# Will this change to a Trainium2 kernel pass its check?

The kernel runs 3 model parts in a row (sana, mpt1b, qwenmoe) on the 8 cores of one Trainium2 chip. It is written with Tile and Bass and kept as a source tree under src/, which a build step joins into one file. The check builds it, runs it in the instruction-level simulator with the race detector on, and compares the outputs with a reference. The source before the change passes.

## The change

~~~diff
--- a/src/sana/order.py
+++ b/src/sana/order.py
@@ -68,16 +68,14 @@
     project.turn_query(k, 2)
     mix.attend(k, 2)
     project.turn_query(k, 3)
-    up.prepare(k)
     mix.turn(k, 2)
     mix.attend(k, 3)
-    up.finish(k)
     mix.turn(k, 3)
     ln_mid.put_means(k)
     next_mid.share_means(k)
 def mlp(k):
     acts.use(k, acts.GELU)
-    pe.warm(k, 26, 5)
+    pe.warm(k, 26, 3)
     out.step(k, 0)
     out.step(k, 1)
     ln_mid.turn(k, 0)
@@ -88,8 +86,10 @@
     out.step(k, 3)
     ln_mid.turn(k, 2)
     out.share(k, 2)
+    up.prepare(k)
     ln_mid.turn(k, 3)
     out.share(k, 3)
+    up.finish(k)
     ln_mid.root(k, 0)
     up.step(k, 0)
     ln_mid.root(k, 1)
~~~

## Review

The diff moves up.prepare and up.finish from the attention function of src/sana/order.py into mlp, and lowers the last argument of pe.warm from 5 to 3. This look reads lines 1 to 80 of order.py to learn which calls stand before and after the two moved calls.

~~~text
$ cat -n src/sana/order.py | sed -n '1,80p'
1	from src.common import acts, consts, exchange, pe, stream
2	from src.mpt1b import alibi
3	from src.mpt1b import ln_mid as next_mid
4	from src.qwenmoe import tables
5	from src.sana import dense, down, ln_in, ln_mid, mix, out, plan, project, state, up
6	def load(k, loads):
7	    exchange.open_doors(k)
8	    consts.fill(k)
9	    plan.clear_chunks(k)
10	    ln_in.load(k, 0, k.nc.scalar)
11	    consts.load_tables(k)
12	    consts.load_vectors(k, 0, k.nc.scalar)
13	    k.core = k.nc.sync.partition_id()
14	    k.head0 = plan.first_column(k.nc.sync, k.core)
15	    k.nc.sync.wait_ge(k.sem("chunks"), 2)
16	    stream.issue(k, loads[0:1])
17	    ln_in.load(k, 1, k.nc.sync)
18	    stream.issue(k, loads[1:2])
19	    k.nc.gpsimd.wait_ge(k.sem("chunks"), 2)
20	    k.nc.gpsimd.wait_ge(stream.filled(k, "sana.wv"), 16 * plan.HEAD_PARTS)
21	    consts.load_vectors(k, 1, k.nc.gpsimd)
22	    dense.load_rows(k)
23	    tables.load(k)
24	    plan.load_rests(k)
25	    for t in (2, 3):
26	        ln_in.load(k, t, k.nc.sync)
27	    stream.issue(k, loads[2:3])
28	    out.load(k)
29	    out.add_bias(k)
30	    stream.issue(k, loads[3:])
31	def attention(k):
32	    acts.use(k, acts.LOG_EXP)
33	    state.clear(k)
34	    ln_mid.clear(k)
35	    up.clear(k)
36	    ln_in.measure(k, 0)
37	    consts.cast_tables(k)
38	    ln_in.normalize(k, 0)
39	    consts.turn_vectors(k, 0)
40	    ln_in.turn(k, 0)
41	    ln_in.measure(k, 1)
42	    pe.warm(k, 20, 1)
43	    for t in range(4):
44	        project.keys(k, t)
45	        if t < 3:
46	            ln_in.normalize(k, t + 1)
47	            ln_in.turn(k, t + 1)
48	        if t == 2:
49	            ln_mid.share_means(k)
50	        if t < 2:
51	            ln_in.measure(k, t + 2)
52	        else:
53	            alibi.load(k, t - 2)
54	        project.values(k, t)
55	    consts.turn_vectors(k, 1)
56	    k.pool.wait_ge(k.sem("door"), 16)
57	    project.query(k, 0)
58	    state.gather(k)
59	    project.query(k, 1)
60	    project.turn_query(k, 0)
61	    mix.attend(k, 0)
62	    project.query(k, 2)
63	    mix.turn(k, 0)
64	    project.turn_query(k, 1)
65	    mix.attend(k, 1)
66	    project.query(k, 3)
67	    mix.turn(k, 1)
68	    project.turn_query(k, 2)
69	    mix.attend(k, 2)
70	    project.turn_query(k, 3)
71	    up.prepare(k)
72	    mix.turn(k, 2)
73	    mix.attend(k, 3)
74	    up.finish(k)
75	    mix.turn(k, 3)
76	    ln_mid.put_means(k)
77	    next_mid.share_means(k)
78	def mlp(k):
79	    acts.use(k, acts.GELU)
80	    pe.warm(k, 26, 5)
~~~

The lines showed attention calling up.clear at 35, up.prepare at 71 and up.finish at 74; the mlp body was cut off after line 80, so its order there remains unread. The import at line 5 points to src/sana/up.py. This look asks what prepare, finish, clear and step read, write, wait on and signal.

~~~text
$ cat -n src/sana/up.py | sed -n '1,80p'
1	from src.common.arena import SIDE
2	from src.common.exchange import wait
3	from src.common.kit import ACT, ALU, P
4	from src.common.outbox import post, turn_out
5	from src.common.pe import chain
6	from src.common.stream import filled
7	from src.sana.config import B_M, B_UP, BIAS, BLOCKS, BROW_PARTS, CHUNKS, COLS, F_UP, UP
8	from src.sana.dense import product
9	from src.sana.plan import COL_PARTS, COL_RESTS
10	def clear(k):
11	    k.nc.vector.memset(k.buf["hidR"][:], 0.0)
12	def prepare(k):
13	    nc, b, w = k.nc, k.buf, k.buf["sana.wup"]
14	    nc.vector.tensor_copy(b["bcol"][:], b["cols"][:, B_M : B_M + CHUNKS]).then_inc(k.sem("bcol"), 1)
15	    nc.tensor.wait_ge(k.sem("bcol"), 1)
16	    nc.tensor.wait_ge(filled(k, "sana.wup"), 16 * COL_PARTS)
17	    nc.tensor.wait_ge(k.sem("rest.sana.wup"), 16 * COL_RESTS)
18	    nc.tensor.wait_ge(k.free[SIDE], BIAS)
19	    bank = k.bank[SIDE][:, 0:COLS]
20	    for j in range(CHUNKS):
21	        g = j % 4
22	        row = b["bcol"][:, j : j + 1].to_broadcast([P, 32])
23	        last = nc.tensor.matmul(bank[32 * g : 32 * g + 32, :], row, w[:, j, :], start=j < 4, stop=j + 4 >= CHUNKS)
24	    last.then_inc(k.full[SIDE], 1)
25	    high, low = b["bpart"][:, 0, :], b["bpart"][:, 1, :]
26	    nc.scalar.wait_ge(k.full[SIDE], BIAS + 1)
27	    nc.scalar.activation(high, bank, ACT.Identity, scale=1 / 32).then_inc(k.sem("up_p"), 1)
28	    nc.vector.wait_ge(k.sem("up_p"), 1)
29	    nc.vector.scalar_tensor_tensor(low, bank, 1 / 32, high, ALU.mult, ALU.subtract).then_inc(k.free[SIDE], 1)
30	def finish(k):
31	    nc, b = k.nc, k.buf
32	    nc.tensor.wait_ge(k.sem("brow"), 16 * BROW_PARTS)
33	    nc.tensor.wait_ge(k.free[SIDE], BIAS + 1)
34	    pairs = [(b["ones"][:, :], b["bpart"][:, j, :]) for j in range(2)]
35	    pairs.append((b["ones"][0:1, :], b["brow"][0:1, B_UP : B_UP + COLS]))
36	    chain(nc, k.bank[SIDE][:, 0:COLS], pairs).then_inc(k.full[SIDE], 1)
37	    nc.scalar.wait_ge(k.full[SIDE], BIAS + 2)
38	    nc.scalar.copy(b["bvec"][:], k.bank[SIDE][:, 0:COLS]).then_inc(k.free[SIDE], 1)
39	def step(k, t):
40	    nc, b, n = k.nc, k.buf, UP + t
41	    wait(k, nc.tensor, "h2", t)
42	    acc = product(k, n, t, "h2T", "sana.wup", COL_PARTS)
43	    ut = b["ut"][:, t % 2, :]
44	    nc.vector.wait_ge(k.sem("mid_p"), t + 1)
45	    if t >= 2:
46	        nc.vector.wait_ge(k.sem("up_h"), t - 1)
47	    nc.vector.wait_ge(k.full[n % 4], n // 4 + 1)
48	    nc.vector.scalar_tensor_tensor(ut, acc, b["midr"][:, t : t + 1], b["bvec"][:], ALU.mult, ALU.add).then_inc(k.free[n % 4], 1)
49	    if t >= 2:
50	        m = F_UP[t - 2]
51	        nc.scalar.wait_ge(k.full[4 + m % 3], m // 3 + 1)
52	    nc.scalar.wait_ge(k.free[n % 4], n // 4 + 1)
53	    nc.scalar.activation(b["hs"][:, t % 2, 0:COLS], ut, ACT.Gelu_apprx_tanh).then_inc(k.sem("up_h"), 1)
54	def turn(k, t):
55	    nc, b = k.nc, k.buf
56	    m = F_UP[t]
57	    nc.tensor.wait_ge(k.sem("up_h"), t + 1)
58	    bank = turn_out(k, m, b["hs"][:, t % 2, :], BLOCKS)
59	    nc.vector.wait_ge(k.full[4 + m % 3], m // 3 + 1)
60	    nc.vector.tensor_copy(b["hidO"][:, t, :], bank[:, 0:256])
61	    nc.vector.tensor_copy(b["hidR"][0:24, t, :], bank[0:24, 256:384]).then_inc(k.free[4 + m % 3], 1)
62	    k.pool.wait_ge(k.free[4 + m % 3], m // 3 + 1)
63	    post(k, b["hidT"], b["hidO"], b["hidR"], "hid", t)
~~~

up.py showed prepare waiting for free[SIDE] to reach BIAS at 18, full[SIDE] BIAS+1 at 26, finish using BIAS+1 and BIAS+2, and bcol read from cols at 14. Hazards opened: other users of the SIDE bank or its counts, and later overwriting of cols, bcol, bpart, brow. The grep asks who else names SIDE, BIAS, those tiles and pe.warm.

~~~text
$ grep -rnE '\bSIDE\b|\bBIAS\b|\bbcol\b|bpart|"brow"|bvec|"cols"|pe\.warm|def warm' src
src/mpt1b/down.py:1:from src.common.arena import SIDE
src/mpt1b/down.py:47:    total = k.bank[SIDE][:, cols]
src/mpt1b/down.py:49:    nc.tensor.wait_ge(k.free[SIDE], REDUCE + piece)
src/mpt1b/down.py:50:    chain(nc, total, [(b["ident"][:, :], b["m.got"][:, i % 2, r, cols]) for r in range(8)]).then_inc(k.full[SIDE], 1)
src/mpt1b/down.py:51:    nc.vector.wait_ge(k.full[SIDE], REDUCE + piece + 1)
src/mpt1b/down.py:52:    nc.vector.tensor_tensor(b["m.ys"][:, i, cols], total, b["m.x1"][:, i, cols], op=ALU.add).then_inc(k.free[SIDE], 1)
src/mpt1b/down.py:53:    k.pool.wait_ge(k.free[SIDE], REDUCE + piece + 1)
src/mpt1b/order.py:7:    pe.warm(k, 24, 5)
src/mpt1b/order.py:9:    pe.warm(k, 20, 5)
src/mpt1b/order.py:26:    pe.warm(k, 12, 8)
src/mpt1b/order.py:32:    pe.warm(k, 8, 8)
src/mpt1b/attend.py:1:from src.common.arena import SIDE
src/mpt1b/attend.py:9:    nc.tensor.wait_ge(k.free[SIDE], TURN + i + 1)
src/mpt1b/qkv.py:2:from src.common.arena import SIDE
src/mpt1b/qkv.py:16:        nc.scalar.wait_ge(k.full[SIDE], TURN + i - 1)
src/mpt1b/qkv.py:34:    nc.tensor.wait_ge(k.free[SIDE], TURN + i)
src/mpt1b/qkv.py:35:    bank = k.bank[SIDE][:].bitcast(BF)
src/mpt1b/qkv.py:36:    flip(nc, bank, [b["m.qk"][:, i % 2, P * g : P * (g + 1)] for g in range(4)], b["ident"]).then_inc(k.full[SIDE], 1)
src/mpt1b/qkv.py:37:    nc.vector.wait_ge(k.full[SIDE], TURN + i + 1)
src/mpt1b/qkv.py:39:    nc.vector.tensor_copy(out, bank[:, 0:512].rearrange("p (g f) -> p g f", g=4)).then_inc(k.free[SIDE], 1)
src/qwenmoe/project.py:1:from src.common.arena import SIDE
src/qwenmoe/project.py:15:    k.nc.sync.wait_ge(k.free[SIDE], REDUCE + 1)
src/qwenmoe/rows.py:1:from src.common.arena import SIDE
src/qwenmoe/rows.py:47:    nc.tensor.wait_ge(k.free[SIDE], SQUARES)
src/qwenmoe/rows.py:48:    total = k.bank[SIDE][:, 0:1]
src/qwenmoe/rows.py:49:    chain(nc, total, [(tables.get(k, "same"), b["q.s2"][:, j : j + 1]) for j in range(2)]).then_inc(k.full[SIDE], 1)
src/qwenmoe/rows.py:50:    nc.vector.wait_ge(k.full[SIDE], SQUARES + 1)
src/qwenmoe/rows.py:51:    nc.vector.tensor_scalar(b["q.ms"][:], total[0:QKV_ROWS], 1.0 / DIM, EPS, ALU.mult, ALU.add).then_inc(k.free[SIDE], 1)
src/qwenmoe/rows.py:52:    k.pool.wait_ge(k.free[SIDE], SQUARES + 1)
src/qwenmoe/rows.py:61:    gain = b["cols"][:, G_A : G_A + CHUNKS].rearrange("p (c g) -> p g c", g=4).unsqueeze(3).to_broadcast([P, 4, 4, GROUP])
src/sana/mix.py:1:from src.common.arena import SIDE
src/sana/mix.py:9:        nc.tensor.wait_ge(k.free[SIDE], STATE + 1)
src/sana/config.py:12:STATE, BIAS, SIDE_END = 2, 3, 5
src/sana/order.py:42:    pe.warm(k, 20, 1)
src/sana/order.py:80:    pe.warm(k, 26, 5)
src/sana/order.py:103:    pe.warm(k, 8, 5)
src/sana/order.py:108:    pe.warm(k, 24, 5)
src/sana/order.py:110:    pe.warm(k, 10, 5)
src/sana/state.py:1:from src.common.arena import SIDE
src/sana/state.py:7:    nc, b, bank = k.nc, k.buf, k.bank[SIDE]
(91 lines in all)
~~~

The grep was cut at 40 of 91 lines; it showed STATE 2 and BIAS 3 in src/sana/config.py:12 and SIDE used in sana by mix.py and state.py, but not all users of the small tiles, nor pe.warm's definition. The changed third argument of pe.warm leads to src/common/pe.py; what does it select, and what orders its writes?

~~~text
$ cat -n src/common/pe.py | sed -n '1,45p'
1	from src.common.arena import SIDE
2	def chain(nc, out, pairs, first=True, close=True):
3	    for i, (lhsT, rhs) in enumerate(pairs):
4	        last = nc.tensor.matmul(out, lhsT, rhs, start=first and i == 0, stop=close and i == len(pairs) - 1)
5	    return last
6	def flip_by_products(nc, bank, blocks, ident):
7	    for j, block in enumerate(blocks):
8	        rows, w = block.shape[0], block.shape[1]
9	        last = nc.tensor.matmul(bank[0:w, 128 * j : 128 * j + rows], block, ident[0:rows, 0:rows], start=True, stop=True)
10	    return last
11	def flip(nc, bank, blocks, ident, pitch=128):
12	    for j, block in enumerate(blocks):
13	        rows, w = block.shape[0], block.shape[1]
14	        last = nc.tensor.transpose(bank[0:w, j * pitch : j * pitch + rows], block, ident[0:rows, 0:rows])
15	    return last
16	def warm(k, n, uses):
17	    k.nc.tensor.wait_ge(k.free[SIDE], uses)
18	    for _ in range(n):
19	        k.nc.tensor.matmul(k.bank[SIDE][:, 0:128], k.buf["ident"][:], k.buf["ident"][:], start=True, stop=True)
~~~

The SIDE hazard hangs on where its counts are set, and the mlp body in src/sana/order.py was cut off after line 80. This look asks which calls stand around the moved prepare and finish, and what follows on the engines up to the end of the block.

~~~text
$ cat -n src/sana/order.py | sed -n '78,125p'
78	def mlp(k):
79	    acts.use(k, acts.GELU)
80	    pe.warm(k, 26, 5)
81	    out.step(k, 0)
82	    out.step(k, 1)
83	    ln_mid.turn(k, 0)
84	    out.share(k, 0)
85	    out.step(k, 2)
86	    ln_mid.turn(k, 1)
87	    out.share(k, 1)
88	    out.step(k, 3)
89	    ln_mid.turn(k, 2)
90	    out.share(k, 2)
91	    ln_mid.turn(k, 3)
92	    out.share(k, 3)
93	    ln_mid.root(k, 0)
94	    up.step(k, 0)
95	    ln_mid.root(k, 1)
96	    up.step(k, 1)
97	    up.turn(k, 0)
98	    ln_mid.root(k, 2)
99	    up.turn(k, 1)
100	    up.step(k, 2)
101	    ln_mid.root(k, 3)
102	    up.turn(k, 2)
103	    pe.warm(k, 8, 5)
104	    up.step(k, 3)
105	    up.turn(k, 3)
106	    alibi.make(k)
107	    acts.use(k, acts.LOG_EXP)
108	    pe.warm(k, 24, 5)
109	    down.step(k, 0)
110	    pe.warm(k, 10, 5)
111	    for t in range(1, 4):
112	        down.step(k, t)
~~~

pe.py:16-19 showed the third argument is a free[SIDE] count waited for before identity products into that bank; order.py:78-112 showed mlp, with ln_mid.turn, out.share and ln_mid.root around the new places. Open hazards: overwritten cols, brow, bcol, bpart or bvec; lost waits on bvec; engine cycles. This grep asks where those tiles lie and who names them.

~~~text
$ grep -rnE 'bcol|bpart|brow|bvec|"cols"|SIDE =|"ones"' src
src/qwenmoe/rows.py:61:    gain = b["cols"][:, G_A : G_A + CHUNKS].rearrange("p (c g) -> p g c", g=4).unsqueeze(3).to_broadcast([P, 4, 4, GROUP])
src/qwenmoe/attend.py:50:        last = nc.tensor.matmul(_part(bank, j, 0, slice(PAST, PAST + 1)), b["q.new"][:, j, :], b["ones"][:, 0:1], start=False, stop=True)
src/sana/state.py:13:        for out, right in ((bank[0:w, 129 * g : 129 * g + w], None), (bank[0:w, 129 * g + 128 : 129 * g + 129], b["ones"][:, 0:1])):
src/sana/plan.py:17:    "brow": ("keep", 1408, (1, BROW), BF),
src/sana/plan.py:32:    "bvec": ("work", 30464, (P, COLS), F32),
src/sana/plan.py:38:    "bcol": ("work", 30208, (P, CHUNKS), BF),
src/sana/plan.py:39:    "bpart": ("work", 31584, (P, 2, COLS), BF),
src/sana/dense.py:14:        nc.tensor.wait_ge(k.sem("brow"), 16 * BROW_PARTS)
src/sana/dense.py:15:        pairs.append((b["ones"][0:1, :], b["brow"][0:1, bias : bias + COLS]))
src/sana/dense.py:20:    row, at = k.buf["brow"], 0
src/sana/dense.py:22:        k.nc.gpsimd.dma_start(out=row[0:1, at : at + COLS], in_=k.ins[name][:].unsqueeze(0)).then_inc(k.sem("brow"), 16)
src/sana/up.py:14:    nc.vector.tensor_copy(b["bcol"][:], b["cols"][:, B_M : B_M + CHUNKS]).then_inc(k.sem("bcol"), 1)
src/sana/up.py:15:    nc.tensor.wait_ge(k.sem("bcol"), 1)
src/sana/up.py:22:        row = b["bcol"][:, j : j + 1].to_broadcast([P, 32])
src/sana/up.py:25:    high, low = b["bpart"][:, 0, :], b["bpart"][:, 1, :]
src/sana/up.py:32:    nc.tensor.wait_ge(k.sem("brow"), 16 * BROW_PARTS)
src/sana/up.py:34:    pairs = [(b["ones"][:, :], b["bpart"][:, j, :]) for j in range(2)]
src/sana/up.py:35:    pairs.append((b["ones"][0:1, :], b["brow"][0:1, B_UP : B_UP + COLS]))
src/sana/up.py:38:    nc.scalar.copy(b["bvec"][:], k.bank[SIDE][:, 0:COLS]).then_inc(k.free[SIDE], 1)
src/sana/up.py:48:    nc.vector.scalar_tensor_tensor(ut, acc, b["midr"][:, t : t + 1], b["bvec"][:], ALU.mult, ALU.add).then_inc(k.free[n % 4], 1)
src/common/arena.py:5:ACC, FLIP, SIDE = (0, 1, 2, 3), (4, 5, 6), 7
src/common/ln_rows.py:46:            gain = b["cols"][0:w, s.gain + c : s.gain + c + 1]
src/common/ln_rows.py:47:            bias = None if s.bias is None else b["cols"][0:w, s.bias + c : s.bias + c + 1]
src/common/consts.py:12:    "ones": ("keep", 256, (P, P), BF),
src/common/consts.py:13:    "cols": ("keep", 512, (P, 120), F32),
src/common/consts.py:31:    nc.vector.memset(b["ones"][:], 1.0)
src/common/consts.py:71:    out = b["cols"][:, FIRST[part] : FIRST[part] + n]
src/common/ln_cols.py:65:        gain = k.buf["cols"][0:w, s.gain + g : s.gain + g + 1]
~~~

SIDE is bank 7, keyed to src/common/arena.py:5; brow lies in keep at 1408 and bcol, bvec and bpart in work at 30208, 30464 and 31584 (src/sana/plan.py:17-39). The memory hazard turns on overlapping tiles. This look at plan.py asks which sana tiles share those work bytes.

~~~text
$ cat -n src/sana/plan.py | sed -n '1,78p'
1	import concourse.bass as bass
2	from src.common.kit import BF, F32, P
3	from src.common.stream import wide
4	from src.sana.config import BROW, CHUNKS, COLS, DIM, HEAD_COLS, ONES, REPEATED, TILES
5	CORE = ("core_a", "core_b", "hbm")
6	SHARDS = {
7	    "sana_w_o": (None, CORE), "sana_b_o": (CORE,), "sana_g_m": (CORE,),
8	    "sana_w_mup": (None, CORE), "sana_b_mup": (CORE,), "sana_w_mdown": (None, CORE), "sana_b_mdown": (CORE,),
9	}
10	BUFFERS = {
11	    "x": ("c", 0, (P, TILES, DIM), BF),
12	    "h": ("a", 0, (P, TILES, CHUNKS, P), BF),
13	    "mixT": ("b", 0, (P, TILES, CHUNKS, P), BF),
14	    "h2T": ("a", 0, (P, TILES, CHUNKS, P), BF),
15	    "hidT": ("b", 0, (P, TILES, CHUNKS, P), BF),
16	    **{f"y0_{t}": ("c", 4480 * t, (P, 8, COLS), BF) for t in range(TILES - 1)},
17	    "brow": ("keep", 1408, (1, BROW), BF),
18	    "bo": ("keep", 2560, (P, COLS), BF),
19	    "xres": ("keep", 4832, (P, TILES, COLS), BF),
20	    "x1": ("keep", 7072, (P, TILES, COLS), F32),
21	    "lnst": ("keep", 11552, (P, TILES, 5, 6), F32),
22	    "lnmv": ("keep", 12032, (P, TILES, 2), F32),
23	    "lntmp": ("keep", 12064, (P, TILES), F32),
24	    "lnr": ("keep", 12096, (P, TILES), F32),
25	    "midst": ("keep", 12128, (P, TILES, 1, 6), F32),
26	    "midgot": ("keep", 12224, (P, TILES, 8, 6), F32),
27	    "midmv": ("keep", 12992, (P, TILES, 2), F32),
28	    "midtmp": ("keep", 13024, (P, TILES), F32),
29	    "midr": ("keep", 13056, (P, TILES), F32),
30	    "midmean": ("keep", 1024, (P, TILES), F32),
31	    "mid0": ("keep", 1056, (P, TILES), F32),
32	    "bvec": ("work", 30464, (P, COLS), F32),
33	    "ut": ("work", 31584, (P, 2, COLS), F32),
34	    "midwg": ("work", 33824, (P, 8, 19), F32),
35	    "midws": ("work", 34432, (P, 19), F32),
36	    "midwm": ("work", 34528, (P, 19), F32),
37	    "midwb": ("work", 34624, (P, 19), F32),
38	    "bcol": ("work", 30208, (P, CHUNKS), BF),
39	    "bpart": ("work", 31584, (P, 2, COLS), BF),
40	    "kt": ("work", 0, (P, TILES, HEAD_COLS), BF),
41	    "vt": ("work", 2304, (P, TILES, HEAD_COLS), BF),
42	    "qs": ("work", 4608, (P, 2, HEAD_COLS), BF),
43	    "qT": ("work", 5760, (P, 3, TILES * P), BF),
44	    "saug": ("work", 8832, (P, 3, 132), BF),
45	    "den": ("work", 9632, (P, 2, 3, 4), F32),
46	    "rec": ("work", 9728, (P, 2, 3, 4), F32),
47	    "ms": ("work", 9824, (P, 2, HEAD_COLS), BF),
48	    "mixO": ("work", 10976, (P, TILES, 256), BF),
49	    "mixR": ("work", 13024, (32, TILES, P), BF),
50	    "zs": ("work", 14048, (P, 2, HEAD_COLS), BF),
51	    "h2O": ("work", 15200, (P, TILES, 256), BF),
52	    "h2R": ("work", 17248, (32, TILES, P), BF),
53	    "hs": ("work", 18272, (P, 2, HEAD_COLS), BF),
54	    "hidO": ("work", 19424, (P, TILES, 256), BF),
55	    "hidR": ("work", 21472, (32, TILES, P), BF),
56	    "ys": ("work", 22496, (P, TILES, COLS), BF),
57	}
58	def out_rows(k, t):
59	    return k.buf[f"y0_{t}"][:] if t < TILES - 1 else k.buf["x"][:, t, :].rearrange("p (r c) -> p r c", r=8)
60	def first_column(engine, core):
61	    first = core * HEAD_COLS - ((core + 1) >> 3) * REPEATED
62	    return engine.snap(first.with_bounds(min_val=0, max_val=DIM - HEAD_COLS))
63	def _heads(k, source, bias):
64	    def parts(slot):
65	        cols = bass.ds(k.head0, HEAD_COLS)
66	        rows = source[0:2176, cols].rearrange("(k p) c -> p k c", p=P)
67	        last = [(slot[0:ONES, 17, :], source[2176:DIM, cols]), (slot[ONES : ONES + 1, 17, :], bias[cols].unsqueeze(0))]
68	        return [(slot[:, 0:17, :], rows), *last]
69	    return parts
70	def clear_chunks(k):
71	    v, b = k.nc.vector, k.buf
72	    for name in ("sana.wk", "sana.wv", "sana.wq"):
73	        v.memset(b[name][ONES:P, 17, :], 0.0)
74	    v.memset(b["sana.wo"][0:REPEATED, 14, :], 0.0)
75	    for name in ("sana.wup", "sana.wdown"):
76	        v.memset(b[name][96:P, 17, :], 0.0)
77	    v.memset(b["h"][ONES:P, :, 17, :], 0.0).then_inc(k.sem("chunks"), 1)
78	    v.wait_ge(k.sem("chunks"), 1)
~~~

In plan.py bpart (31584) lies over ut (31584), bvec starts at 30464 after bcol, and midwg starts at 33824. The vector's ut write at up.py:48 waits for a later PE product; the loss of bvec's order remains open. order.py:87-95 puts sana ln_mid.turn and root around the moved calls; which engine signals mid_p, and what do these calls wait for?

~~~text
$ cat -n src/sana/ln_mid.py | sed -n '1,80p'
1	from src.common import ln_cols
2	from src.common.kit import ALU
3	from src.common.outbox import post
4	from src.common.stream import filled
5	from src.sana.config import BLOCKS, COLS, DIM, F_MID, G_M
6	from src.sana.plan import OUT_PARTS, OUT_RESTS
7	NORM = ln_cols.ColumnNorm("mid", 0, 0, 0, COLS, DIM, F_MID, BLOCKS, G_M)
8	def clear(k):
9	    k.nc.vector.memset(k.buf["h2R"][:], 0.0)
10	def share_means(k):
11	    k.nc.vector.wait_ge(filled(k, "sana.wo"), 16 * OUT_PARTS)
12	    k.nc.vector.wait_ge(k.sem("rest.sana.wo"), 16 * OUT_RESTS)
13	    k.nc.vector.wait_ge(k.sem("bo"), 16)
14	    ln_cols.share_means(k, NORM, "sana.wo", "bo")
15	def put_means(k):
16	    b = k.buf
17	    ln_cols.put_means(k, NORM, "sana.wo")
18	    bias = b["midwm"][:, 18:19]
19	    k.nc.vector.tensor_scalar(b["mid0"][:], b["lnmv"][:, :, 0], bias, None, ALU.add).then_inc(k.sem("mid_0"), 1)
20	def turn(k, t):
21	    b = k.buf
22	    ln_cols.turn(k, NORM, t, b["zs"], b["h2O"][:, t, :], b["h2R"][0 : BLOCKS[2], t, :])
23	    post(k, b["h2T"], b["h2O"], b["h2R"], "h2", t)
24	def root(k, t):
25	    ln_cols.root(k, NORM, t)
~~~

sana ln_mid.py did not itself show mid_p's signaller or the waits: turn, root and put_means pass to src/common/ln_cols.py with NORM, and turn then posts on h2. This look at ln_cols.py asks which engines run these and what stands on vector and scalar ahead of the moved calls.

~~~text
$ cat -n src/common/ln_cols.py | sed -n '12,91p'
12	    means: int
13	    cols: int
14	    width: int
15	    flips: tuple
16	    blocks: tuple
17	    gain: int
18	def share_means(k, s, weight, rows=None):
19	    nc, b, sem = k.nc, k.buf, k.sem("mid_w")
20	    sums, chunks = b[s.tag + "ws"], b[weight].shape[1]
21	    nc.vector.tensor_reduce(sums[:, 0:chunks], b[weight][:, :, 0 : s.cols], AX.X, ALU.add).then_inc(sem, 1)
22	    if rows is not None:
23	        nc.vector.tensor_reduce(sums[:, chunks : chunks + 1], b[rows][:], AX.X, ALU.add).then_inc(sem, 1)
24	    k.pool.wait_ge(sem, s.sums + (1 if rows is None else 2))
25	    gather_rows(k, b[s.tag + "wg"][:], sums[:], arrival(k, s.tag + "w", 0))
26	def put_means(k, s, weight):
27	    nc, b, sem = k.nc, k.buf, k.sem("mid_m")
28	    mean, back, w = b[s.tag + "wm"], b[s.tag + "wb"], b[weight]
29	    chunks = w.shape[1]
30	    high, low = w[:, :, s.cols], w[:, :, s.cols + 1]
31	    nc.vector.wait_ge(arrival(k, s.tag + "w", 0), 16)
32	    nc.vector.tensor_reduce(back[:], b[s.tag + "wg"][:].rearrange("p r c -> p c r"), AX.X, ALU.add).then_inc(sem, 1)
33	    nc.vector.wait_ge(sem, s.means + 1)
34	    nc.vector.tensor_scalar(mean[:], back[:], 1.0 / s.width, None, ALU.mult).then_inc(sem, 1)
35	    nc.vector.wait_ge(sem, s.means + 2)
36	    nc.vector.tensor_copy(high, mean[:, 0:chunks]).then_inc(sem, 1)
37	    nc.vector.wait_ge(sem, s.means + 3)
38	    nc.vector.tensor_copy(back[:, 0:chunks], high).then_inc(sem, 1)
39	    nc.vector.wait_ge(sem, s.means + 4)
40	    nc.vector.tensor_tensor(low, mean[:, 0:chunks], back[:, 0:chunks], op=ALU.subtract).then_inc(sem, 1)
41	def center(k, s, i, n, acc, before, first, x1, z):
42	    nc, b = k.nc, k.buf
43	    mean = b[s.tag + "mean"][:, i : i + 1]
44	    nc.vector.wait_ge(k.full[n % 4], n // 4 + 1)
45	    nc.vector.tensor_reduce(mean, acc[:, s.cols : s.cols + 2], AX.X, ALU.add).then_inc(k.sem("mid_c"), 1)
46	    nc.vector.tensor_tensor(x1, acc[:, 0 : s.cols], before, op=ALU.add).then_inc(k.free[n % 4], 1)
47	    if i >= 2:
48	        m = s.flips[i - 2]
49	        nc.vector.wait_ge(k.full[4 + m % 3], m // 3 + 1)
50	    nc.vector.wait_ge(k.sem("mid_c"), s.tiles + i + 1)
51	    nc.vector.wait_ge(k.free[n % 4], n // 4 + 1)
52	    nc.vector.tensor_scalar(z[:, i % 2, 0 : s.cols], x1, mean, first, ALU.subtract, ALU.subtract).then_inc(k.sem("mid_z"), 1)
53	def share(k, s, i, x1):
54	    nc, b, sem = k.nc, k.buf, k.sem("mid_s")
55	    stats(nc, b[s.tag + "st"][:, i], x1, s.cols).then_inc(sem, 1)
56	    k.pool.wait_ge(sem, s.tiles + i + 1)
57	    gather_rows(k, b[s.tag + "got"][:, i], b[s.tag + "st"][:, i, 0, :], arrival(k, s.tag, i))
58	def turn(k, s, i, z, main, rest=None):
59	    nc, m = k.nc, s.flips[i]
60	    nc.tensor.wait_ge(k.sem("mid_z"), s.tiles + i + 1)
61	    bank = turn_out(k, m, z[:, i % 2, :], s.blocks)
62	    nc.scalar.wait_ge(k.full[4 + m % 3], m // 3 + 1)
63	    for g, w in enumerate(s.blocks):
64	        out = main[:, 128 * g : 128 * g + 128] if g < 2 else rest
65	        gain = k.buf["cols"][0:w, s.gain + g : s.gain + g + 1]
66	        last = nc.scalar.activation(out, bank[0:w, 128 * g : 128 * g + 128], ACT.Identity, scale=gain)
67	    last.then_inc(k.free[4 + m % 3], 1)
68	    k.pool.wait_ge(k.free[4 + m % 3], m // 3 + 1)
69	def root(k, s, i):
70	    nc, b, v = k.nc, k.buf, k.sem("mid_v")
71	    mv, square = b[s.tag + "mv"], b[s.tag + "tmp"][:, i : i + 1]
72	    nc.vector.wait_ge(arrival(k, s.tag, i), 16)
73	    nc.vector.bn_aggr(mv[:, i, :], b[s.tag + "got"][:, i].rearrange("p r s -> p (r s)")).then_inc(v, 1)
74	    nc.vector.wait_ge(v, 2 * (s.tiles + i) + 1)
75	    nc.vector.tensor_scalar(square, mv[:, i, 1:2], EPS[0], None, ALU.add).then_inc(v, 1)
76	    k.pool.wait_ge(v, 2 * (s.tiles + i) + 2)
77	    inverse_root_on_pool(k, b[s.tag + "r"][:, i : i + 1], square).then_inc(k.sem("mid_p"), 1)
~~~

ln_cols.py showed mid_p raised at the end of root by inverse_root_on_pool, after pool waits for mid_v, while turn on scalar raises flip counts. The old pe.warm count of 5 equals BIAS + 2, the scalar copy of bvec's release at up.py:38. This look asks whether product in src/sana/dense.py, imported at up.py:8, waits on anything after that copy.

~~~text
$ cat -n src/sana/dense.py | sed -n '1,40p'
1	from src.common.kit import P
2	from src.common.pe import chain
3	from src.common.stream import filled
4	from src.sana.config import BROW_PARTS, CHUNKS, COLS
5	from src.sana.plan import COL_RESTS, OUT_RESTS
6	def product(k, n, t, source, weight, parts, bias=None, repeated=False):
7	    nc, b = k.nc, k.buf
8	    x, w = b[source], b[weight]
9	    nc.tensor.wait_ge(filled(k, weight), 16 * parts)
10	    nc.tensor.wait_ge(k.sem("rest." + weight), 16 * (OUT_RESTS if repeated else COL_RESTS))
11	    nc.tensor.wait_ge(k.free[n % 4], n // 4)
12	    pairs = [(x[:, t, c, :], w[:, c, :]) for c in range(CHUNKS)]
13	    if bias is not None:
14	        nc.tensor.wait_ge(k.sem("brow"), 16 * BROW_PARTS)
15	        pairs.append((b["ones"][0:1, :], b["brow"][0:1, bias : bias + COLS]))
16	    acc = k.bank[n % 4][:, 0 : w.shape[2]]
17	    chain(nc, acc, pairs).then_inc(k.full[n % 4], 1)
18	    return acc
19	def load_rows(k):
20	    row, at = k.buf["brow"], 0
21	    for name in ("sana_b_mup", "sana_b_mdown"):
22	        k.nc.gpsimd.dma_start(out=row[0:1, at : at + COLS], in_=k.ins[name][:].unsqueeze(0)).then_inc(k.sem("brow"), 16)
23	        at += COLS
24	    source = k.ins["sana_b_o"][:].unsqueeze(0).to_broadcast([P, COLS])
25	    k.nc.gpsimd.dma_start(out=k.buf["bo"][:], in_=source).then_inc(k.sem("bo"), 16)
~~~

product in dense.py:9-17 waits for weights and free[n % 4]; no line there waits on SIDE. Still open: another wait on free[SIDE] that reaches BIAS + 2, a tile tracker that adds order, or extra waits in post, wait or the pool root. This grep asks for every free[SIDE] wait, the allocation calls, and those definitions.

~~~text
$ grep -rnE 'wait_ge\(k\.free\[(SIDE|7)\]|TileContext|tile_pool|\.tile\(|alloc_|sbuf_tensor|SIDE_END|def inverse_root_on_pool|def wait\b|def post\b|def turn_out|critical|def use\b' src
src/mpt1b/down.py:49:    nc.tensor.wait_ge(k.free[SIDE], REDUCE + piece)
src/mpt1b/down.py:53:    k.pool.wait_ge(k.free[SIDE], REDUCE + piece + 1)
src/mpt1b/config.py:13:TURN, REDUCE, SIDE_END = 5, 9, 13
src/mpt1b/attend.py:9:    nc.tensor.wait_ge(k.free[SIDE], TURN + i + 1)
src/mpt1b/qkv.py:34:    nc.tensor.wait_ge(k.free[SIDE], TURN + i)
src/qwenmoe/tables.py:7:    eye = np.tile(np.eye(PAIRS).reshape(1, -1), (P, 1))
src/qwenmoe/tables.py:8:    pick = np.tile(np.eye(TOKENS, GROUP), (P // TOKENS, 1))
src/qwenmoe/tables.py:9:    same = np.tile(np.pad(np.eye(TOKENS), ((0, GROUP - TOKENS),) * 2), (P // GROUP,) * 2)
src/qwenmoe/project.py:15:    k.nc.sync.wait_ge(k.free[SIDE], REDUCE + 1)
src/qwenmoe/rows.py:47:    nc.tensor.wait_ge(k.free[SIDE], SQUARES)
src/qwenmoe/rows.py:52:    k.pool.wait_ge(k.free[SIDE], SQUARES + 1)
src/sana/mix.py:9:        nc.tensor.wait_ge(k.free[SIDE], STATE + 1)
src/sana/config.py:12:STATE, BIAS, SIDE_END = 2, 3, 5
src/sana/state.py:10:    nc.tensor.wait_ge(k.free[SIDE], STATE)
src/sana/ln_in.py:19:            engine.wait_ge(k.free[SIDE], 1)
src/sana/up.py:18:    nc.tensor.wait_ge(k.free[SIDE], BIAS)
src/sana/up.py:33:    nc.tensor.wait_ge(k.free[SIDE], BIAS + 1)
src/common/acts.py:3:def use(k, tables):
src/common/norm.py:10:def inverse_root_on_pool(k, out, square):
src/common/section.py:13:    with k.tc.tile_critical(name=name, done=done):
src/common/kit.py:23:            self.sems[name] = self.tc.alloc_semaphore(name)
src/common/arena.py:12:    slab = nc.sbuf_tensor("arena", [P, BASE + sum(REGIONS.values()) - nc.sbuf_base], mybir.dt.uint8)
src/common/arena.py:24:        k.buf[name] = k.nc.alloc_sbuf_tensor_at(name, list(shape), dtype, offset=start_of(region) + offset)
src/common/stream.py:11:        k.buf[name] = k.nc.alloc_sbuf_tensor_at(name, [P, *shape], BF, offset=start_of(region) + offset)
src/common/consts.py:68:        nc.tensor.wait_ge(k.free[SIDE], part)
src/common/exchange.py:12:def wait(k, engine, what, t):
src/common/pe.py:17:    k.nc.tensor.wait_ge(k.free[SIDE], uses)
src/common/outbox.py:4:def turn_out(k, m, rows, widths):
src/common/outbox.py:11:def post(k, into, main, rest, what, t):
~~~

The grep's list of free[SIDE] waits shows sana ones at mix.py:9, state.py:10, ln_in.py:19, up.py:18 and 33, plus pe.py:17 and consts.py:68, and section.py:13 opens a tile_critical block. Whether root's pool helper or a shared scalar instruction adds order after the bvec copy is open; where do shared helpers use scalar or pool?

~~~text
$ grep -rnE 'nc\.scalar|inverse_root_on_pool|pool\.|engine\.wait_ge|tile_critical|drain|barrier' src/common
src/common/acts.py:4:    k.nc.scalar.preload_act_table_set(tables)
src/common/norm.py:7:    nc.scalar.activation(scratch, var, ACT.Ln, bias=eps).then_inc(sem, 1)
src/common/norm.py:8:    nc.scalar.wait_ge(sem, count + 1)
src/common/norm.py:9:    nc.scalar.activation(out, scratch, ACT.Exp, scale=-0.5).then_inc(sem, 1)
src/common/norm.py:10:def inverse_root_on_pool(k, out, square):
src/common/norm.py:12:    return k.pool.tensor_tensor(out, square, half, op=ALU.pow)
src/common/section.py:13:    with k.tc.tile_critical(name=name, done=done):
src/common/section.py:16:        k.pool.emit()
src/common/section.py:21:    k.pool.nop().then_inc(k.end, 1)
src/common/ln_rows.py:23:    nc.scalar.wait_ge(v, 2 * (s.tiles + i) + 2)
src/common/ln_rows.py:41:        engine = nc.scalar if by_act else nc.vector
src/common/ln_rows.py:42:        engine.wait_ge(k.full[4 + m % 3], m // 3 + 1)
src/common/ln_rows.py:49:                last = nc.scalar.activation(out, source, ACT.Identity, bias=0.0 if bias is None else bias, scale=gain)
src/common/consts.py:54:    k.nc.scalar.dma_start(out=k.buf["tables"][:], in_=k.table["tables"][:, :]).then_inc(k.sem("tables"), 16)
src/common/exchange.py:14:    engine.wait_ge(arrival(k, what, t), sum(ADDS[n % RING : n + 1 : RING]))
src/common/exchange.py:16:    k.pool.wait_ge(k.sem("sent"), k.sent)
src/common/exchange.py:19:    k.nc.gpsimd.remote_sem_update_broadcast(k.sem("door"), k.sem("sent"), bir_kernel_barrier=GROUP)
src/common/exchange.py:22:    return k.pool.remote_dma_broadcast_einops(dst, src, remote_sem=sem, local_sem=k.sem("sent"), **pattern)
src/common/exchange.py:33:    k.pool.remote_sem_update_broadcast(k.sem(name), k.sem("sent"))
src/common/exchange.py:40:    k.pool.by_core(send)
src/common/exchange.py:42:    k.pool.by_core(lambda core: core.rank == 0 and k.nc.gpsimd.wait_ge(sem, ENGINES * CORES * pieces))
src/common/ln_cols.py:5:from src.common.norm import inverse_root_on_pool, stats
src/common/ln_cols.py:24:    k.pool.wait_ge(sem, s.sums + (1 if rows is None else 2))
src/common/ln_cols.py:56:    k.pool.wait_ge(sem, s.tiles + i + 1)
src/common/ln_cols.py:62:    nc.scalar.wait_ge(k.full[4 + m % 3], m // 3 + 1)
src/common/ln_cols.py:66:        last = nc.scalar.activation(out, bank[0:w, 128 * g : 128 * g + 128], ACT.Identity, scale=gain)
src/common/ln_cols.py:68:    k.pool.wait_ge(k.free[4 + m % 3], m // 3 + 1)
src/common/ln_cols.py:76:    k.pool.wait_ge(v, 2 * (s.tiles + i) + 2)
src/common/ln_cols.py:77:    inverse_root_on_pool(k, b[s.tag + "r"][:, i : i + 1], square).then_inc(k.sem("mid_p"), 1)
~~~

The last result showed root's helper as a pool operation (norm.py:10-12) and no scalar instruction in it. Those lines did not show the whole of src/sana/out.py, which stays unread. One open question is whether the check reports the bvec copy and read as unordered.

## Verdict

1. The change moves up.prepare and up.finish to mlp, around ln_mid.turn 3 and out.share 3, and lowers the first warm count in mlp from 5 to 3.
2. Before, finish's scalar copy into bvec raised free[SIDE] to BIAS + 2 = 3 + 2 = 5 (config.py:12, up.py:38). pe.warm made the tensor engine wait for 5 (pe.py:17), so later products, and the vector waiting on them at up.py:47, came after the copy.
3. Now that warm waits for 3 and stands before finish. The next wait for 5 is order.py:103, after up.step 0, 1 and 2.
4. up.step 0 reads bvec on vector at up.py:48. It waits for mid_p, raised by pool (ln_cols.py:76-77, norm.py:12), and for full[n % 4] from a product whose waits are weights, free[n % 4] and h2 (dense.py:9-11, up.py:41). The h2 post follows scalar work of turn, which precedes finish on scalar. No line read orders the copy before this read: the heaviest risk, and it likely fires.
5. SIDE bank: the warm's count 3 matches prepare's BIAS wait at up.py:18; the tensor engine's order separates warm and prepare. Closed.
6. bpart over ut (plan.py:33,39): the ut write waits for a product behind finish's reads on the tensor engine. Closed.
7. Deadlock: turn 3's mid_z and prepare's bcol come from vector; ln_cols.py and up.py show no cycle. out.py was not read, so this stays open but light.

Forecast: data race.

## The check

~~~text
tile_stack_sana_mpt1b_qwenmoe.py: 46 modules, 1911 lines
E   concourse.bass_interp.WorkerRaceCondition: Worker process crashed during simulation: 1 (exit code 1), 2 (exit code 1), 3 (exit code 1), 4 (exit code 1), 7 (exit code 1)
E   Worker 1 raised bass_rust.RaceCondition: Single-core race (core 0)
E   READ(timed_kernel/bvec_125) without proper synchronization with prior op WRITE(timed_kernel/bvec_125) which is Activation instruction #86, but this READ is only synchronized with Activation instructions through #85.
E   Prior Instruction I-1284 : ACT TensorCopy wait:S[full7]>=5 out=[dt.float32@timed_kernel/bvec_125_set:[[280, 128], [1, 280]]] in=[dt.float32@bank7_set:[[512, 128], [1, 280]]]  update:S[free7]++1 layer=timed_kernel
E   Current Instruction I-1313 : DVE TensorScalarPtr wait:S[full0]>=6 out=[dt.float32@timed_kernel/ut_126_set:[[560, 128], [1, 280]]] in=[dt.float32@bank0_set:[[512, 128], [1, 280]], dt.float32@timed_kernel/midr_122_set:[[4, 128], [1, 1]], dt.float32@timed_kernel/bvec_125_set:[[280, 128], [1, 280]]] op0=AluOpType.mult reverse0=False op1=AluOpType.add reverse1=False apply_transpose=False is_tensor_scalar_addr=False is_scalar_tensor_tensor=True is_tensor_tensor_scan=False negate_second_output=False  update:S[free0]++1 layer=timed_kernel
E   Prior WRITE AP: PhysicalAccessPattern(ap=[[280, 128], [1, 280]], offset=0, dtype=dt.float32, dynamic_ap_info=None, memref='timed_kernel/bvec_125', memsetref='timed_kernel/bvec_125_set', shape_register=None, bass_ap=None)
E   Current READ AP: PhysicalAccessPattern(ap=[[280, 128], [1, 280]], offset=0, dtype=dt.float32, dynamic_ap_info=None, memref='timed_kernel/bvec_125', memsetref='timed_kernel/bvec_125_set', shape_register=None, bass_ap=None)
E   Shadow view of prior WRITE:883
E   Shadow view of current READ:883
E   Prior Instruction Traceback:
E     File "test_sim_stack_sana_mpt1b_qwenmoe.py", line 1161, in test_tile_stack_sana_mpt1b_qwenmoe
E       _rtest()
E     File "test_sim_stack_sana_mpt1b_qwenmoe.py", line 867, in test_tile_stack_sana_mpt1b_qwenmoe
E       _ret = tile_stack_sana_mpt1b_qwenmoe_kernel(tc, ins, outs)
E     File "src/main.py:8, in tile_stack_sana_mpt1b_qwenmoe_kernel
E       schedule__run(tc, ins, outs)
E     File "src/schedule.py:43, in schedule__run
E       sana_order__mlp(k)
E     File "src/sana/order.py:92, in sana_order__mlp
E       sana_up__finish(k)
E     File "src/sana/up.py:38, in sana_up__finish
E       nc.scalar.copy(b["bvec"][:], k.bank[common_arena__SIDE][:, 0:sana_config__COLS]).then_inc(k.free[common_arena__SIDE], 1)
E   Current Instruction Traceback:
E     File "test_sim_stack_sana_mpt1b_qwenmoe.py", line 1161, in test_tile_stack_sana_mpt1b_qwenmoe
E       _rtest()
E     File "test_sim_stack_sana_mpt1b_qwenmoe.py", line 867, in test_tile_stack_sana_mpt1b_qwenmoe
E       _ret = tile_stack_sana_mpt1b_qwenmoe_kernel(tc, ins, outs)
E     File "src/main.py:8, in tile_stack_sana_mpt1b_qwenmoe_kernel
E       schedule__run(tc, ins, outs)
E     File "src/schedule.py:43, in schedule__run
E       sana_order__mlp(k)
E     File "src/sana/order.py:94, in sana_order__mlp
E       sana_up__step(k, 0)
E     File "src/sana/up.py:48, in sana_up__step
E       nc.vector.scalar_tensor_tensor(ut, acc, b["midr"][:, t : t + 1], b["bvec"][:], common_kit__ALU.mult, common_kit__ALU.add).then_inc(k.free[n % 4], 1)
E   caused by RuntimeError: in instruction I-1313: OpDebugInfo(OpDebugInfoData { op_name: None, tensorizer_id: None, filename: Some("tile_stack_sana_mpt1b_qwenmoe.py"), lineno: Some(1629), bass_funcname: Some("sana_up__step"), kernel_name: Some("test_tile_stack_sana_mpt1b_qwenmoe:timed_kernel"), 
E   (The other workers' errors are in this exception's `raised`, and on stderr.)
1 failed
~~~

## Finding the cause

The check did report the unordered pair: the scalar copy into bvec (up.py:38, full7 at 5) against the vector read (up.py:48), covered only through Activation #85. src/sana/out.py, imported at order.py:5, was left unread. Which engines does it use beside the moved calls, and can a vector wait before up.step 0 close a cycle with it?

~~~text
$ cat -n src/sana/out.py | sed -n '1,60p'
1	import concourse.bass as bass
2	from src.common.exchange import wait
3	from src.common.kit import ALU, P
4	from src.common import ln_cols
5	from src.sana import ln_mid
6	from src.sana.config import COLS, OUT, ROWS, TILES
7	from src.sana.dense import product
8	from src.sana.plan import OUT_PARTS
9	def load(k):
10	    source = k.ins["sana_x"][:, bass.ds(k.core * COLS, COLS)].rearrange("(t p) c -> p t c", p=P)
11	    for t in range(TILES):
12	        k.nc.sync.dma_start(out=k.buf["xres"][:, t, :], in_=source[:, ROWS[t], :]).then_inc(k.sem("xres"), 16)
13	def add_bias(k):
14	    nc, b = k.nc, k.buf
15	    nc.gpsimd.wait_ge(k.sem("bo"), 16)
16	    nc.gpsimd.wait_ge(k.sem("xres"), 16 * TILES)
17	    for t in range(TILES):
18	        nc.gpsimd.tensor_tensor(b["x1"][:, t, :], b["xres"][:, t, :], b["bo"][:], op=ALU.add).then_inc(k.sem("out_p"), 1)
19	def step(k, t):
20	    nc, b = k.nc, k.buf
21	    n = OUT + t
22	    if t == 0:
23	        nc.tensor.wait_ge(k.sem("mid_m"), 5)
24	        nc.vector.wait_ge(k.sem("mid_0"), 1)
25	    wait(k, nc.tensor, "mix", t)
26	    acc = product(k, n, t, "mixT", "sana.wo", OUT_PARTS, repeated=True)
27	    x1 = b["x1"][:, t, :]
28	    nc.vector.wait_ge(k.sem("out_p"), t + 1)
29	    ln_cols.center(k, ln_mid.NORM, t, n, acc, x1, b["mid0"][:, t : t + 1], x1, b["zs"])
30	def share(k, t):
31	    ln_cols.share(k, ln_mid.NORM, t, k.buf["x1"][:, t, :])
~~~

out.py showed out.step using tensor, then vector through center, and share passing to ln_cols.share on vector and pool; no line there waits for up.step, so a vector wait at the start of up.step 0 meets only work issued earlier. Does such a wait on free[SIDE] at BIAS + 2 cure the bvec race?

The message names the READ of bvec by the DVE instruction from up.py:48, called from order.py:94, against the WRITE of bvec by the ACT copy from up.py:38, called from order.py:92. The copy raises free[SIDE] to BIAS + 2, which is 3 + 2 = 5. Before the change, pe.warm(k, 26, 5) made the tensor engine wait for that count, and the vector followed through its waits on the later products. The change lowers that argument to 3, as finish now comes after this warm. The next wait for 5 is the warm at order.py:103, after up.step 0. The vector's waits there, mid_p from pool and full[n % 4] from the tensor engine, carry nothing from the copy.

~~~diff
--- a/src/sana/up.py
+++ b/src/sana/up.py
@@ -41,6 +41,8 @@
     wait(k, nc.tensor, "h2", t)
     acc = product(k, n, t, "h2T", "sana.wup", COL_PARTS)
     ut = b["ut"][:, t % 2, :]
+    if t == 0:
+        nc.vector.wait_ge(k.free[SIDE], BIAS + 2)
     nc.vector.wait_ge(k.sem("mid_p"), t + 1)
     if t >= 2:
         nc.vector.wait_ge(k.sem("up_h"), t - 1)
~~~

The vector engine waits for the bvec copy before the first read, and later reads follow in its own order. The copy depends only on work issued before up.step 0, so no cycle is likely. The check likely passes, with the moved calls and the earlier warm kept.

~~~text
tile_stack_sana_mpt1b_qwenmoe.py: 46 modules, 1913 lines
Relative error of output 0 in the simulator: 2.824e-03
Relative error of output 1 in the simulator: 4.236e-03
Relative error of output 2 in the simulator: 5.108e-03
1 passed
~~~

## Why

In src/sana/up.py, finish copies the SIDE bank into bvec on scalar (line 38), raising free[SIDE] to 5. Before the change, pe.warm(k, 26, 5) held the tensor engine for that count, ahead of the product up.step 0 awaits; ln_mid.turn's scalar work also followed the copy, and pool awaited it (ln_cols.py:68) before root's mid_p. The change puts finish behind that warm, now at 3, and behind all four turns. The failing run reported a RaceCondition: the read at up.py:48 against that copy. With a vector wait for free[SIDE] at 5 in up.step 0, the check passed. The runs do not isolate which earlier order sufficed. In these versions, the first bvec read held where a tensor or vector wait for free[SIDE] at 5 stood between copy and read, and raced where none did.

Read before the verdict: src/sana/order.py:1-80, src/sana/up.py:1-80, src/common/pe.py:1-45, src/sana/order.py:78-125, src/sana/plan.py:1-78, src/sana/ln_mid.py:1-80, src/common/ln_cols.py:12-91, src/sana/dense.py:1-40.
